# Will this change to a Trainium2 kernel pass its check?

The kernel runs 3 model parts in a row (loftr, citri, dsdec) on the 8 cores of one Trainium2 chip. It is written with Tile and Bass and kept as a source tree under src/, which a build step joins into one file. The check builds it, runs it in the instruction-level simulator with the race detector on, and compares the outputs with a reference. The source before the change passes.

## The change

~~~diff
--- a/src/citri/taps.py
+++ b/src/citri/taps.py
@@ -3,12 +3,18 @@
 from src.common.sync import Section
 def diag(k, c):
     return k["diag_a" if c < 2 else "diag_b"][:, c % 2]
-def run(k):
-    with Section(k, "citri_taps", pool="ident taps diag_a diag_b") as s:
-        shape = [128, TAPS, 2, 128]
-        for c in range(HALF):
-            taps = k["taps"][:, :].rearrange("p (j h c) -> p j h c", j=TAPS, h=2)[:, :, :, c:c + 1]
-            s.pool(k.nc.gpsimd.tensor_tensor(diag(k, c).rearrange("p j (h e) -> p j h e", h=2),
-                                             k["ident"][:, :].unsqueeze(1).unsqueeze(1).to_broadcast(shape),
-                                             taps.to_broadcast(shape), ALU.mult))
+def by_pool(k, c):
+    with Section(k, f"citri_taps{c}", pool="ident taps " + ("diag_a" if c < 2 else "diag_b")) as s:
+        shape = [128, TAPS, 128]
+        for h in range(2):
+            taps = k["taps"][:, :].rearrange("p (j h c) -> p j h c", j=TAPS, h=2)[:, :, h, c:c + 1]
+            s.pool(k.nc.gpsimd.tensor_tensor(diag(k, c)[:, :, 128 * h:128 * h + 128],
+                                             k["ident"][:, :].unsqueeze(1).to_broadcast(shape), taps.to_broadcast(shape), ALU.mult))
+def by_dve(k, s, c):
+    for j in range(TAPS):
+        for h in range(2):
+            tap = 8 * j + HALF * h + c
+            m = k.nc.vector.tensor_scalar(diag(k, c)[:, j, 128 * h:128 * h + 128], k["ident"][:, :], k["taps"][:, tap:tap + 1],
+                                          None, ALU.mult)
+    return s.dve(m)
 
--- a/src/common/sync.py
+++ b/src/common/sync.py
@@ -17,6 +17,7 @@
             assert all(e in self.uses for e in ENGINES if self.count[e]), "an engine's tensors are not listed"
         return self.guard.__exit__(*error)
     def early(self, mark, names):
+        mark = (self.k.lines.get(mark[0], mark[0]), mark[1]) if isinstance(mark[0], str) else mark
         self.done.setdefault(mark, []).extend(self.k[n][:] for n in names.split())
     def _mark(self, engine, inst):
         self.count[engine] += 1
--- a/src/common/vectors.py
+++ b/src/common/vectors.py
@@ -1,6 +1,6 @@
 from src.common.arena import Slot
 from src.common.names import BF16, F32
-from src.common.sync import Section, wait
+from src.common.sync import wait
 EARLY = {"loftr_g_a": 4, "loftr_b_a": 4, "loftr_b_q": 4, "loftr_g_m": 4, "loftr_b_m": 4, "loftr_b_mup": 8}
 LATE = {"citri_g_a0": 8, "citri_b_a0": 8, "citri_b_up0": 16, "citri_b_down0": 8, "citri_b_sq0": 1, "dsdec_g_a": 16,
         "dsdec_g_m": 16, "spare": 1}
@@ -11,11 +11,11 @@
         ("citri_b_down0", 512), ("citri_b_ex0", 0), ("citri_b_ex0", 512)]
 def slots():
     return [
-        Slot("vec_rows", (128, 128), BF16, "const", 2816, "load", "taps"),
+        Slot("vec_rows", (128, 128), BF16, "const", 2816, "load", "keys"),
         Slot("tap_rows", (128, 128), BF16, "const", 3072, "load", "taps"),
         Slot("vecs", (128, FIRST), F32, "const", 3328, "load", "end"),
         Slot("vecs2", (128, COUNT - FIRST), F32, "const", 3456, "load", "end"),
-        Slot("taps", (128, TAPS), F32, "const", 3776, "load", "taps"),
+        Slot("taps", (128, TAPS), F32, "const", 3776, "load", "mlp"),
         Slot("bias", (8, 512), BF16, "const", 4160, "load", "end"),
     ]
 def of(k, name, i=0, count=1):
@@ -42,9 +42,9 @@
             for r in which]
 def taps(k):
     return [("tap_rows", k["tap_rows"][0:TAPS, :], k.ins["citri_taps0"][:, :].rearrange("j (c e) -> (j c) e", e=128))]
-def turn(k, name, rows, source, out, first, bank):
+def turn(k, s, rows, source, out, first, bank, *ready):
     nc, turned = k.nc, k.bank16(bank)
-    with Section(k, name, pe=f"{source} ident b{bank}", dve=f"{out} b{bank}") as s:
-        wait(nc.vector, s.pe(nc.tensor.transpose(turned[:, 0:rows], k[source][0:rows, :], k["ident"][0:rows, 0:rows])))
-        s.dve(nc.vector.tensor_copy(k[out][:, :], turned[:, first:rows]))
+    wait(nc.tensor, *ready)
+    wait(nc.vector, s.pe(nc.tensor.transpose(turned[:, 0:rows], k[source][0:rows, :], k["ident"][0:rows, 0:rows])))
+    return s.dve(nc.vector.tensor_copy(k[out][:, :], turned[:, first:rows]))
 
--- a/src/dsdec/cache.py
+++ b/src/dsdec/cache.py
@@ -2,10 +2,10 @@
 from src.dsdec.config import LATC, OWN_HEADS, PASTC, ROT, SEQS
 BANK = {"dve": 6, "act": 7}
 PIECES = [(b, c) for b in range(SEQS) for c in range(0, LATC, 2)] + [(b, LATC) for b in range(0, SEQS, 2)]
-def piece(k, s, i, engine, last=()):
+def piece(k, s, i, engine, last=(), bank=None):
     nc, (b, c) = k.nc, PIECES[i]
     rows = ROT if c == LATC else 128
-    ps = k.bank16(BANK[engine])[0:rows, :].rearrange("p (x s e) -> p x s e", x=2, s=PASTC)
+    ps = k.bank16(bank or BANK[engine])[0:rows, :].rearrange("p (x s e) -> p x s e", x=2, s=PASTC)
     wait(nc.tensor, *last)
     for x in range(2):
         for n in range(PASTC):
@@ -24,6 +24,7 @@
     for n, i in enumerate(numbers):
         engine = engines[n % len(engines)]
         last[engine] = piece(k, s, i, engine, last[engine])
+    return last
 def touched(numbers, engines=("act", "dve")):
     out = {"pe": {"ident"}}
     for n, i in enumerate(numbers):
--- a/src/loftr/attn_out.py
+++ b/src/loftr/attn_out.py
@@ -4,13 +4,15 @@
 from src.loftr.config import CHUNKS, ROWS, SIDE
 TILES = {"a": (0, ROWS), "b": (ROWS, SIDE)}
 BANKS = {"a": 4, "b": 5}
-def run(k, s, mixed, low, high):
-    nc, done = k.nc, {}
-    wait(nc.tensor, low, high)
+def start(k, *ready):
+    nc = k.nc
+    wait(nc.tensor, *ready)
     for t, (_, rows) in TILES.items():
         out = k.bank(BANKS[t])[0:rows, :]
         add_bias(k, out, "loftr_b_o", rows=rows)
         nc.tensor.matmul(out, k["ident"][0:rows, 0:rows], k["x" + t][0:rows, :], start=False, stop=False)
+def run(k, s, mixed, meanwhile):
+    nc, done = k.nc, {}
     for t, (first, rows) in TILES.items():
         out = k.bank(BANKS[t])[0:rows, :]
         for c in range(CHUNKS):
@@ -20,9 +22,11 @@
         done[t] = s.pe(m)
     a, b = norm_in.normed(k, s, k.bank(BANKS["a"]), k.bank(BANKS["b"])[0:SIDE, :], k["x2na"][:, :], k["x2nb"][0:SIDE, :],
                           (done["a"],), (done["b"],))
+    meanwhile()
+    h2 = norm_in.turned(k, s, k["x2na"], k["x2nb"], k["h2T"], "loftr_g_m", "loftr_b_m", (0, 1), a, b)
     for t, ready in (("a", a), ("b", b)):
         rows = TILES[t][1]
         wait(nc.scalar, ready)
-        s.act(nc.scalar.copy(k["x2" + t][0:rows, :], k.bank(BANKS[t])[0:rows, :]))
-    return norm_in.turned(k, s, k["x2na"], k["x2nb"], k["h2T"], "loftr_g_m", "loftr_b_m", (0, 1), a, b)
+        m = s.act(nc.scalar.copy(k["x2" + t][0:rows, :], k.bank(BANKS[t])[0:rows, :]))
+    return h2, m
 
--- a/src/loftr/keys.py
+++ b/src/loftr/keys.py
@@ -11,11 +11,12 @@
     for c in range(CHUNKS):
         m = k.nc.tensor.matmul(out, k["hT"][:, c, first:first + rows], weight[:, c, :], start=False, stop=c == CHUNKS - 1)
     return s.pe(m)
-def run(k, s, ready):
-    nc = k.nc
+def biases(k):
     for what, bank in BANKS.items():
         rows = TILES[what[1]][1]
         add_bias(k, k.bank(bank)[0:rows, :], "loftr_b_" + what[0], rows=rows)
+def run(k, s, ready):
+    nc = k.nc
     done = {what: project(k, s, what, ready if what == "ka" else ()) for what in BANKS}
     low, expd, key = {}, {}, {}
     for t, (_, rows) in TILES.items():
--- a/src/loftr/load.py
+++ b/src/loftr/load.py
@@ -10,7 +10,7 @@
     return [(n, k[n][:, :, :], k.ins["loftr_" + n][:, :].rearrange("(c p) n -> p c n", p=128)) for n in slots]
 def fills(k):
     nc = k.nc
-    nc.gpsimd.memset(k["sbd"][:, :, :], 0.0)
+    nc.gpsimd.memset(k["sx"][:, :, :], 0.0)
     nc.gpsimd.memset(k["vxa"][:, :, 64:65], 1.0)
     nc.gpsimd.memset(k["vxb"][:, :, 64:65], 1.0)
 
--- a/src/loftr/mix.py
+++ b/src/loftr/mix.py
@@ -1,27 +1,50 @@
 from src.common.names import ALU
 from src.common.sync import wait
-from src.loftr.config import CHUNKS, TOKENS
-DEN, NUM = (0, 1), (2, 3)
-def run(k, s, ks, low, high):
-    nc, done = k.nc, {}
-    view = {b: k.bank(b)[:, 0:2 * TOKENS].rearrange("p (c t) -> p c t", c=2) for b in DEN + NUM}
-    wait(nc.tensor, ks)
-    for banks, weight in ((DEN, "ksbd"), (NUM, "sbd")):
-        for i in range(CHUNKS):
-            m = nc.tensor.matmul(view[banks[i // 2]][:, i % 2, :], k[weight][:, i, :], k["qT"][:, i, :], start=True, stop=True)
-            if i % 2:
-                done[banks[i // 2]] = s.pe(m)
-        wait(nc.tensor, low, high)
-    v, inverse, marks = nc.vector, [], []
+from src.loftr.config import CHUNKS, HEAD, ROWS, SIDE, TOKENS
+TILES = {"a": (0, ROWS, (0, 1)), "b": (ROWS, SIDE, (2, 3))}
+DEN, TURN = 5, (6, 0)
+def denominators(k, s, ready):
+    nc, v, marks = k.nc, k.nc.vector, {}
+    wait(nc.tensor, *ready)
+    for n, (t, (first, rows, _)) in enumerate(TILES.items()):
+        for c in range(CHUNKS):
+            m = nc.tensor.matmul(k.bank(DEN)[0:rows, 8 * n + 2 * c:8 * n + 2 * c + 2], k["qT"][:, c, first:first + rows],
+                                 k["sx"][:, c, HEAD::HEAD + 1], start=True, stop=True)
+        marks[t] = s.pe(m)
+    wait(v, marks["b"])
+    for n, (t, (_, rows, _)) in enumerate(TILES.items()):
+        marks[t] = s.dve(v.tensor_scalar(k["inv"][0:rows, n, :], k.bank(DEN)[0:rows, 8 * n:8 * n + 8], 1e-6, None, ALU.add))
+    for n, (t, (_, rows, _)) in enumerate(TILES.items()):
+        wait(v, marks[t])
+        marks[t] = s.dve(v.reciprocal(k["inv"][0:rows, n, :], k["inv"][0:rows, n, :]))
+    return marks
+def run(k, s, ready, meanwhile):
+    nc, v, done = k.nc, k.nc.vector, {}
+    inverse = denominators(k, s, ready)
+    for t, (first, rows, banks) in TILES.items():
+        for c in range(CHUNKS):
+            m = nc.tensor.matmul(k.bank(banks[c // 2])[0:rows, 130 * (c % 2):130 * (c % 2) + 130], k["qT"][:, c, first:first + rows],
+                                 k["sx"][:, c, :], start=True, stop=True)
+            if c % 2:
+                done[t, c // 2] = s.pe(m)
     for half in range(2):
-        part = slice(2 * half, 2 * half + 2)
-        wait(v, done[DEN[half]])
-        m = s.dve(v.tensor_scalar(k["num"][:, part, :], view[DEN[half]], 1e-6, None, ALU.add))
-        wait(v, m)
-        inverse.append(s.dve(v.reciprocal(k["num"][:, part, :], k["num"][:, part, :])))
-    for half in range(2):
-        part = slice(2 * half, 2 * half + 2)
-        wait(v, done[NUM[half]], inverse[half])
-        marks.append(s.dve(v.tensor_tensor(k["mixT"][:, part, :], view[NUM[half]], k["num"][:, part, :], ALU.mult)))
+        for n, (t, (_, rows, banks)) in enumerate(TILES.items()):
+            num = k.bank(banks[half])[0:rows, 0:260].rearrange("p (h n) -> p h n", n=HEAD + 1)[:, :, 0:HEAD]
+            inv = k["inv"][0:rows, n, 4 * half:4 * half + 4].unsqueeze(2).to_broadcast([rows, 4, HEAD])
+            wait(v, done[t, half], inverse[t])
+            out = k["mix" + t][0:rows, 256 * half:256 * half + 256].rearrange("p (h n) -> p h n", n=HEAD)
+            done[t, half] = s.dve(v.tensor_tensor(out, num, inv, ALU.mult))
+    meanwhile()
+    marks = []
+    for half, bank in enumerate(TURN):
+        ps = k.bank16(bank)[:, 0:2 * TOKENS].rearrange("p (c t) -> p c t", c=2)
+        wait(nc.tensor, done["a", half], done["b", half])
+        for c in range(2):
+            cols = slice(256 * half + 128 * c, 256 * half + 128 * c + 128)
+            nc.tensor.transpose(ps[:, c, 0:ROWS], k["mixa"][:, cols], k["ident"][:, :])
+            m = nc.tensor.transpose(ps[:, c, ROWS:TOKENS], k["mixb"][0:SIDE, cols], k["ident"][0:SIDE, 0:SIDE])
+        m, out = s.pe(m), k["mixT"][:, 2 * half:2 * half + 2, :]
+        wait(nc.scalar if half else v, m)
+        marks.append(s.act(nc.scalar.copy(out, ps)) if half else s.dve(v.tensor_copy(out, ps)))
     return marks
 
--- a/src/loftr/mlp.py
+++ b/src/loftr/mlp.py
@@ -3,8 +3,8 @@
 from src.common.vectors import add_bias, of
 from src.loftr.attn_out import TILES
 from src.loftr.config import CHUNKS, HIDDEN, TOKENS
-UP = (2, 3, 6, 7)
-DOWN = {("a", 0): 0, ("a", 1): 1, ("b", 0): 4, ("b", 1): 5}
+UP = (2, 3, 6, 0)
+DOWN = {("a", 0): 1, ("b", 0): 4, ("a", 1): 5, ("b", 1): 7}
 def up(k, s, ready):
     nc, marks = k.nc, []
     wait(nc.tensor, *ready)
@@ -19,7 +19,8 @@
                 marks.append(s.act(nc.scalar.activation(k["hidT"][:, h, :], out[:, h % 2, :], ACT.Gelu_apprx_tanh,
                                                         bias=of(k, "loftr_b_mup", h))))
     return marks
-def biases(k):
+def biases(k, *ready):
+    wait(k.nc.tensor, *ready)
     for (t, half), bank in DOWN.items():
         rows = TILES[t][1]
         add_bias(k, k.bank(bank)[0:rows, 0:256], "loftr_b_mdown", rows=rows, cols=slice(256 * half, 256 * half + 256))
--- a/src/loftr/norm_in.py
+++ b/src/loftr/norm_in.py
@@ -24,7 +24,8 @@
         affine = turn.affine_act if c > 1 else turn.affine_dve
         marks.append(affine(k, s, out[:, c, :], views[c // 2][:, c % 2, :], of(k, gain, c), of(k, bias, c)))
     return marks[1], marks[3]
-def run(k, s):
+def run(k, s, *vectors):
     a, b = normed(k, s, k["xa"][:, :], k["xb"][0:SIDE, :], k["xna"][:, :], k["xnb"][0:SIDE, :])
+    wait(k.nc.scalar, *vectors)
     return turned(k, s, k["xna"], k["xnb"], k["hT"], "loftr_g_a", "loftr_b_a", (0, 1), a, b)
 
--- a/src/loftr/plan.py
+++ b/src/loftr/plan.py
@@ -12,8 +12,7 @@
         Slot("qT", (128, CHUNKS, TOKENS), BF16, w, 5472, "query", "mix"),
         Slot("part", (128, LAND), BF16, w, 6848, "keys", "state"),
         Slot("land_state", (128, 8, LAND), BF16, w, 7392, "load", "state"),
-        Slot("sbd", (128, CHUNKS, 128), BF16, w, 11552, "load", "mix"),
-        Slot("ksbd", (128, CHUNKS, 128), BF16, w, 12576, "state", "mix"),
+        Slot("sx", (128, CHUNKS, 130), BF16, w, 11552, "load", "mix"),
         Slot("vxa", (128, HEADS, 65), BF16, w, 13600, "load", "keys"),
         Slot("vxb", (128, HEADS, 65), BF16, w, 14656, "load", "keys"),
         Slot("ka", (128, 512), BF16, w, 15712, "keys", "keys"),
@@ -27,7 +26,9 @@
         Slot("keb", (128, 512), BF16, w, 28352, "keys", "keys"),
         Slot("qm", (128, CHUNKS, TOKENS), F32, w, 23232, "query", "query"),
         Slot("qe", (128, CHUNKS, TOKENS), BF16, w, 25984, "query", "query"),
-        Slot("num", (128, CHUNKS, TOKENS), F32, w, 23232, "mix", "mix"),
+        Slot("mixa", (128, 512), BF16, w, 23232, "mix", "mix"),
+        Slot("mixb", (128, 512), BF16, w, 24256, "mix", "mix"),
+        Slot("inv", (128, 2, HEADS), F32, w, 25280, "mix", "mix"),
         Slot("b_q1", (128, 4), F32, w, 29376, "load", "query"),
         Slot("stats", (128, 12), F32, w, 29440, "norm_in", "mlp"),
         Slot("stat_a", (128, 2), F32, w, 29504, "norm_in", "mlp"),
--- a/src/loftr/run.py
+++ b/src/loftr/run.py
@@ -1,39 +1,59 @@
-from src.citri import conv
-from src.common import warm
+from src.citri import conv, taps
+from src.common import vectors, warm
 from src.common.names import ACT
 from src.common.sync import Section
+from src.dsdec import cache
 from src.loftr import attn_out, handover, keys, mix, mlp, norm_in, query, state
 def front(k):
-    with Section(k, "loftr_front", pe="xna xnb hT ident pick bias w_k w_v ka kb vxa vxb b0 b1 b2 b3 b4 b5",
+    with Section(k, "loftr_front",
+                 pe="vec_rows tap_rows xna xnb hT ident pick bias w_k w_v ka kb vxa vxb b0 b1 b2 b3 b4 b5 b6 b7",
                  act="primed half hT vecs kma kea kmb keb vxa part b1 b4",
-                 dve="xa xb stats statsb stat_a stat_b xna xnb vecs hT kma kmb kea keb ka kb vxb part b0 b2 b3 b5",
+                 dve="xa xb stats statsb stat_a stat_b xna xnb vecs vecs2 taps hT kma kmb kea keb ka kb vxb part b0 b2 b3 b5 b6 b7",
                  pool="stat_a stat_b half") as s:
         warm.prime(k, s, ACT.Exp)
-        keys.run(k, s, norm_in.run(k, s))
+        early = vectors.turn(k, s, vectors.FIRST, "vec_rows", "vecs", 0, 7)
+        warm.spin(k, 8, bank=6)
+        ready = norm_in.run(k, s, early)
+        keys.biases(k)
+        s.early(vectors.turn(k, s, vectors.TAPS, "tap_rows", "taps", 0, 6), "taps")
+        vectors.turn(k, s, vectors.COUNT, "vec_rows", "vecs2", vectors.FIRST, 7, early)
+        keys.run(k, s, ready)
 def queries(k):
     with Section(k, "loftr_query", pe="hT w_q b2 b3", act="qm qe primed half", dve="vecs b_q1 qm qe qT b2 b3") as s:
         query.run(k, s)
         warm.prime(k, s, ACT.Gelu_apprx_tanh)
 def middle(k):
     with Section(k, "loftr_middle",
-                 pe="land_state ident ksbd sbd qT mixT w_o xa xb pick bias x2na x2nb h2T w_mup hidT w_mdown xT_lo xT_hi "
-                    "diag_a diag_b un b0 b1 b2 b3 b4 b5 b6 b7",
-                 act="sbd x2a x2b vecs h2T hidT xT_hi edges cstat un hTc vecs2 b1 b2 b3 b4 b5 b6 b7",
-                 dve="pairs ksbd sbd num mixT stats statsb stat_a stat_b x2na x2nb vecs h2T x2a x2b xT_lo edges "
+                 pe="land_state ident sx qT mixa mixb mixT xa xb pick bias x2na x2nb h2T hidT xT_lo xT_hi un lat3 lat4 lat5 "
+                    "b0 b1 b2 b3 b4 b5 b6 b7",
+                 act="sx mixT x2a x2b vecs h2T hidT xT_hi edges cstat un hTc vecs2 latT b0 b1 b2 b3 b4 b5 b6 b7",
+                 dve="sx inv mixa mixb mixT stats statsb stat_a stat_b x2na x2nb vecs h2T x2a x2b ident taps diag_a xT_lo edges "
                      "cstats cstat un hTc vecs2 b0 b1 b2 b3 b4 b5 b6 b7",
                  pool="stat_a stat_b cstat half") as s:
-        marks = state.run(k, s)
-        h2 = attn_out.run(k, s, mix.run(k, s, *marks), *marks[1:])
+        state_in = state.run(k, s)
+        pieces = []
+        def piece(*numbers, bank=None):
+            for i in numbers:
+                pieces.append(cache.piece(k, s, i, "act", pieces[-1] if pieces else (), bank))
+        mixed = mix.run(k, s, state_in, lambda: (attn_out.start(k, *state_in), piece(7)))
+        h2, x2 = attn_out.run(k, s, mixed, lambda: piece(8, 9))
         hidden = mlp.up(k, s, h2)
-        mlp.biases(k)
+        taps.by_dve(k, s, 0)
+        diag = taps.by_dve(k, s, 1)
+        mlp.biases(k, x2)
         y = {("a", 0): mlp.down(k, s, "a", 0, hidden), ("b", 0): mlp.down(k, s, "b", 0), ("a", 1): mlp.down(k, s, "a", 1)}
         _, low = handover.run(k, s, 0, y["a", 0], y["b", 0])
         y["b", 1] = mlp.down(k, s, "b", 1)
-        conv.convolve(k, s, 0, low)
+        s.early(("pe", s.count["pe"]), "w_o w_mup w_mdown")
+        conv.convolve(k, s, 0, low, diag)
         turned, high = handover.run(k, s, 1, y["a", 1], y["b", 1])
         first = conv.convolve(k, s, 1)
+        s.early(first, "diag_a")
         conv.convolve(k, s, 2, high)
-        conv.turned(k, s, *conv.normed(k, s, first, conv.convolve(k, s, 3)))
+        last = conv.convolve(k, s, 3)
+        s.early(last, "diag_b")
+        piece(10, bank=5)
+        conv.turned(k, s, *conv.normed(k, s, first, last))
         for mark in (turned, y["b", 1]):
             s.early(mark, "y0a y0b")
 
--- a/src/loftr/state.py
+++ b/src/loftr/state.py
@@ -1,23 +1,15 @@
-from src.common.names import ALU
 from src.common.sync import wait
 from src.loftr.config import CHUNKS, LAND
-BANK_STATE, BANK_KEYS = 4, 5
+BANK = 4
 def run(k, s):
-    nc, land = k.nc, k["land_state"]
-    keys = k.bank(BANK_KEYS)[:, 0:CHUNKS]
+    nc = k.nc
+    out = k.bank(BANK)[:, 0:LAND]
     for r in range(8):
-        m = nc.tensor.matmul(keys, k["ident"][:, :], land[:, r, 64::65], start=r == 0, stop=r == 7)
-    wait(nc.vector, s.pe(m))
-    ks = s.dve(nc.vector.tensor_tensor(k["ksbd"][:, :, :], keys.unsqueeze(2).to_broadcast([128, CHUNKS, 128]),
-                                       k["pairs"][:, :].unsqueeze(1).to_broadcast([128, CHUNKS, 128]), ALU.mult))
-    state = k.bank(BANK_STATE)[:, 0:LAND]
-    for r in range(8):
-        m = nc.tensor.matmul(state, k["ident"][:, :], land[:, r, :], start=r == 0, stop=r == 7)
+        m = nc.tensor.matmul(out, k["ident"][:, :], k["land_state"][:, r, :], start=r == 0, stop=r == 7)
     m = s.pe(m)
-    state = state.rearrange("p (c n) -> p c n", c=CHUNKS)
+    out = out.rearrange("p (c n) -> p c n", c=CHUNKS)
     wait(nc.scalar, m)
-    low = s.act(nc.scalar.copy(k["sbd"][0:64, :, 0:64], state[0:64, :, 0:64]))
+    low = s.act(nc.scalar.copy(k["sx"][0:64, :, 0:65], out[0:64]))
     wait(nc.vector, m)
-    high = s.dve(nc.vector.tensor_copy(k["sbd"][64:128, :, 64:128], state[64:128, :, 0:64]))
-    return ks, low, high
+    return low, s.dve(nc.vector.tensor_copy(k["sx"][64:128, :, 65:130], out[64:128]))
 
--- a/src/schedule.py
+++ b/src/schedule.py
@@ -23,14 +23,14 @@
     own, side = loftr_load.rows(k)
     k.stream.group("rows_own", nc.sync, own)
     k.stream.group("rows_side", nc.sync, side)
-    k.stream.group("vectors_early", nc.scalar, vectors.rows(k, vectors.EARLY))
-    k.stream.group("bias_early", nc.scalar, vectors.bias_rows(k, range(4)))
+    k.stream.group("vectors_early", nc.scalar, vectors.rows(k, vectors.EARLY) + vectors.bias_rows(k, range(4)))
     k.stream.group("taps", nc.scalar, vectors.taps(k))
-    k.stream.run("stream_loftr", loftr_load.weights(k, "w_k", "w_v", "w_q", "w_o"))
+    k.stream.group("vectors_late", nc.scalar, vectors.rows(k, vectors.LATE) + vectors.bias_rows(k, range(4, 8)))
+    lat = dsdec_load.cache(k)
+    k.stream.run("stream_loftr", loftr_load.weights(k, "w_k", "w_v", "w_q") + lat[0:3] + loftr_load.weights(k, "w_o") + lat[3:4])
     k.stream.group("tables", nc.sync, consts.rest(k, table) + dsdec_load.constants(k))
-    k.stream.run("stream_cache", dsdec_load.cache(k))
-    k.stream.run("stream_loftr2", loftr_load.weights(k, "w_mup", "w_mdown"))
-    k.stream.run("stream_citri", citri_load.weights(k))
+    k.stream.run("stream_loftr2", loftr_load.weights(k, "w_mup") + lat[4:6] + loftr_load.weights(k, "w_mdown"))
+    k.stream.run("stream_citri", citri_load.weights(k) + lat[6:])
     loftr_load.fills(k)
 def stacked(nc, name, rows, cols):
     return nc.dram_tensor(name, [8, rows, cols], BF16)
@@ -49,15 +49,12 @@
             last_layer(k)
 def first_layers(k):
     loads(k)
-    vectors.turn(k, "turn_early", vectors.FIRST, "vec_rows", "vecs", 0, 7)
     loftr.front(k)
+    taps.by_pool(k, 2)
     gather(k, 0, k["land_state"][:, :, :], k["part"][:, :])
-    k.stream.group("vectors_late", k.nc.scalar, vectors.rows(k, vectors.LATE) + vectors.bias_rows(k, range(4, 8)))
+    taps.by_pool(k, 3)
     loftr.queries(k)
-    vectors.turn(k, "turn_taps", vectors.TAPS, "tap_rows", "taps", 0, 5)
-    vectors.turn(k, "turn_late", vectors.COUNT, "vec_rows", "vecs2", vectors.FIRST, 5)
-    taps.run(k)
-    dsdec.turn_cache(k, "cache_a", range(0, 4))
+    dsdec.turn_cache(k, "cache_a", range(0, 7))
     loftr.middle(k)
     rows_to_first(k, 2, [(k.rows0, k["y0a"][:, :]), (k.tail0, k["y0b"][0:32, :])])
     for odd in range(2):
@@ -65,12 +62,12 @@
     rows_from_first(k, 1, k["x48"][:, :], k["y0p"][64:112, :])
     k.stream.run("stream_dsdec", dsdec_load.early(k))
     citri.hidden(k)
-    gather(k, 3, k["land_hsum"][:, :, :], k["hsum"][:, :], last=True)
+    gather(k, 3, k["land_hsum"][:, :, :], k["hsum"][:, :])
     k.stream.run("stream_late", citri_load.scale(k) + dsdec_load.late(k))
     rows_from_first(k, 4, k["y48"][:, :], k["yb"][64:112, :], last=True)
 def last_layer(k):
     dsdec.fill(k, "hT1", "msg_q", "q32", "p32")
-    dsdec.turn_cache(k, "cache_b", range(4, 15))
+    dsdec.turn_cache(k, "cache_b", range(11, 15))
     dsdec.turn_uk(k)
     dsdec.query(k)
     scatter(k, 0, k["land_q"][:, :, :], k["msg_q"][:, :, :])
~~~

## Review

The diff moves tap products, vector turns and cache pieces into other sections and replaces sbd, ksbd and num by sx, mixa, mixb and inv. What does early() of Section in src/common/sync.py record, and how do mark and wait turn into semaphore values?

~~~text
$ cat -n src/common/sync.py | sed -n '1,35p'
1	ENGINES = ("pe", "act", "dve", "pool")
2	def lines(tc):
3	    return {e: tc.alloc_semaphore(f"line_{e}") for e in ENGINES}
4	class Section:
5	    def __init__(self, k, name, **uses):
6	        self.k, self.uses, self.done = k, uses, {}
7	        self.count = dict.fromkeys(ENGINES, 0)
8	        self.guard = k.tc.tile_critical(name=name, done=self.done)
9	    def __enter__(self):
10	        self.guard.__enter__()
11	        return self
12	    def __exit__(self, *error):
13	        if error[0] is None:
14	            for e, names in self.uses.items():
15	                assert self.count[e], f"{e} has no mark"
16	                self.early((self.k.lines[e], self.count[e]), names)
17	            assert all(e in self.uses for e in ENGINES if self.count[e]), "an engine's tensors are not listed"
18	        return self.guard.__exit__(*error)
19	    def early(self, mark, names):
20	        self.done.setdefault(mark, []).extend(self.k[n][:] for n in names.split())
21	    def _mark(self, engine, inst):
22	        self.count[engine] += 1
23	        inst.then_inc(self.k.lines[engine], 1)
24	        return self.k.lines[engine], self.count[engine]
25	    def pe(self, inst):
26	        return self._mark("pe", inst)
27	    def act(self, inst):
28	        return self._mark("act", inst)
29	    def dve(self, inst):
30	        return self._mark("dve", inst)
31	    def pool(self, inst):
32	        return self._mark("pool", inst)
33	def wait(engine, *marks):
34	    for sem, count in marks:
35	        engine.wait_ge(sem, count)
~~~

Those lines showed that Section releases the listed names at the final count per engine. Which latent tiles and banks do the cache pieces 0 to 10 read and write?

~~~text
$ cat -n src/dsdec/cache.py | sed -n '1,44p'
1	from src.common.sync import wait
2	from src.dsdec.config import LATC, OWN_HEADS, PASTC, ROT, SEQS
3	BANK = {"dve": 6, "act": 7}
4	PIECES = [(b, c) for b in range(SEQS) for c in range(0, LATC, 2)] + [(b, LATC) for b in range(0, SEQS, 2)]
5	def piece(k, s, i, engine, last=()):
6	    nc, (b, c) = k.nc, PIECES[i]
7	    rows = ROT if c == LATC else 128
8	    ps = k.bank16(BANK[engine])[0:rows, :].rearrange("p (x s e) -> p x s e", x=2, s=PASTC)
9	    wait(nc.tensor, *last)
10	    for x in range(2):
11	        for n in range(PASTC):
12	            source = k["rot"][:, b + x, n, :] if c == LATC else k[f"lat{b}"][:, n, 128 * (c + x):128 * (c + x) + 128]
13	            m = nc.tensor.transpose(ps[:, x, n, :], source, k["ident"][:, :])
14	    m = s.pe(m)
15	    out = k["rotT"][:, b:b + 2, :] if c == LATC else k["latT"][:, b, c:c + 2, :]
16	    ps = ps.rearrange("p x s e -> p x (s e)")
17	    if engine == "act":
18	        wait(nc.scalar, m)
19	        return (s.act(nc.scalar.copy(out, ps)),)
20	    wait(nc.vector, m)
21	    return (s.dve(nc.vector.tensor_copy(out, ps)),)
22	def pieces(k, s, numbers, engines=("act", "dve")):
23	    last = dict.fromkeys(engines, ())
24	    for n, i in enumerate(numbers):
25	        engine = engines[n % len(engines)]
26	        last[engine] = piece(k, s, i, engine, last[engine])
27	def touched(numbers, engines=("act", "dve")):
28	    out = {"pe": {"ident"}}
29	    for n, i in enumerate(numbers):
30	        (b, c), engine = PIECES[i], engines[n % len(engines)]
31	        out["pe"] |= {"rot" if c == LATC else f"lat{b}", f"b{BANK[engine]}"}
32	        out.setdefault(engine, set()).update({"rotT" if c == LATC else "latT", f"b{BANK[engine]}"})
33	    return {engine: " ".join(sorted(names)) for engine, names in out.items()}
34	def keys_up(k, s):
35	    nc, marks = k.nc, []
36	    for h in range(OWN_HEADS):
37	        ps = k.bank16(BANK["act"] - h)[:, 0:512]
38	        for c in range(LATC):
39	            m = nc.tensor.transpose(ps[:, 128 * c:128 * c + 128], k["w_uk"][:, c, h, :], k["ident"][:, :])
40	        marks.append(s.pe(m))
41	    wait(nc.scalar, marks[1])
42	    s.act(nc.scalar.copy(k["ukT"][:, 0, :], k.bank16(BANK["act"])[:, 0:512]))
43	    wait(nc.vector, marks[1])
44	    s.dve(nc.vector.tensor_copy(k["ukT"][:, 1, :], k.bank16(BANK["act"] - 1)[:, 0:512]))
~~~

Piece 10 in bank 5 waits on the previous act copy alone, so the bank 5 readers before it must be found; pieces 7 to 9 use bank 7 on act. How do mlp.up, mlp.biases and mlp.down write the banks of UP and DOWN, and on which marks?

~~~text
$ cat -n src/loftr/mlp.py | sed -n '1,34p'
1	from src.common.names import ACT, ALU
2	from src.common.sync import wait
3	from src.common.vectors import add_bias, of
4	from src.loftr.attn_out import TILES
5	from src.loftr.config import CHUNKS, HIDDEN, TOKENS
6	UP = (2, 3, 6, 7)
7	DOWN = {("a", 0): 0, ("a", 1): 1, ("b", 0): 4, ("b", 1): 5}
8	def up(k, s, ready):
9	    nc, marks = k.nc, []
10	    wait(nc.tensor, *ready)
11	    for i in range(HIDDEN):
12	        out = k.bank(UP[i // 2])[:, 0:2 * TOKENS].rearrange("p (c t) -> p c t", c=2)
13	        for j in range(CHUNKS):
14	            m = nc.tensor.matmul(out[:, i % 2, :], k["w_mup"][:, j, 128 * i:128 * i + 128], k["h2T"][:, j, :], start=j == 0,
15	                                 stop=j == CHUNKS - 1, skip_group_check=True)
16	        if i % 2:
17	            wait(nc.scalar, s.pe(m))
18	            for h in (i - 1, i):
19	                marks.append(s.act(nc.scalar.activation(k["hidT"][:, h, :], out[:, h % 2, :], ACT.Gelu_apprx_tanh,
20	                                                        bias=of(k, "loftr_b_mup", h))))
21	    return marks
22	def biases(k):
23	    for (t, half), bank in DOWN.items():
24	        rows = TILES[t][1]
25	        add_bias(k, k.bank(bank)[0:rows, 0:256], "loftr_b_mdown", rows=rows, cols=slice(256 * half, 256 * half + 256))
26	def down(k, s, t, half, hidden=()):
27	    nc, (first, rows) = k.nc, TILES[t]
28	    out, cols = k.bank(DOWN[t, half])[0:rows, 0:256], slice(256 * half, 256 * half + 256)
29	    for i in range(HIDDEN):
30	        wait(nc.tensor, *hidden[i:i + 1])
31	        m = nc.tensor.matmul(out, k["hidT"][:, i, first:first + rows], k["w_mdown"][:, i, cols], start=False,
32	                             stop=i == HIDDEN - 1)
33	    wait(nc.vector, s.pe(m))
34	    return s.dve(nc.vector.tensor_tensor(k["y0" + t][0:rows, cols], out, k["x2" + t][0:rows, cols], ALU.add))
~~~

The bank 5 question of piece 10 also needs the later steps of the middle section. Which banks does src/citri/conv.py write and read in convolve, normed and turned, and which marks order them?

~~~text
$ cat -n src/citri/conv.py | sed -n '1,37p'
1	from src.citri.config import CHUNKS, EPS, ROWS, TAPS, chunk
2	from src.citri.taps import diag
3	from src.common import norms, turn
4	from src.common.names import ACT, ALU
5	from src.common.sync import wait
6	from src.common.vectors import of
7	BANKS, TURNED = (6, 7), (0, 1)
8	def convolve(k, s, c, *ready):
9	    nc, out = k.nc, k.bank(BANKS[c // 2])[:, 256 * (c % 2):256 * (c % 2) + 256]
10	    x = k["xT_hi" if c > 1 else "xT_lo"][:, c % 2, :]
11	    wait(nc.tensor, *ready)
12	    for j in range(TAPS):
13	        m = nc.tensor.matmul(out, x[:, j:j + ROWS], diag(k, c)[:, j, :], start=j == 0, stop=j == TAPS - 1, skip_group_check=True)
14	    return s.pe(m)
15	def normed(k, s, low, high):
16	    nc, stat = k.nc, k["cstat"]
17	    root = norms.statistics(k, s, [k.bank(b) for b in BANKS], k["cstats"], stat[:, 0:2], EPS, [(low,), (high,)])
18	    wait(nc.vector, root)
19	    shift = s.dve(nc.vector.tensor_scalar(stat[:, 2:3], stat[:, 0:1], stat[:, 1:2], -1.0, ALU.mult, ALU.mult))
20	    rows = [k["un"][:, 4 * i:4 * i + 4, :].rearrange("p c e -> p (c e)") for i in range(2)]
21	    a = norms.centre(k, s, rows[0], k.bank(BANKS[0]), stat)
22	    wait(nc.scalar, shift)
23	    b = s.act(nc.scalar.activation(rows[1], k.bank(BANKS[1]), ACT.Identity, bias=stat[:, 2:3], scale=stat[:, 1:2]))
24	    return a, b
25	def turned(k, s, *ready):
26	    nc = k.nc
27	    for half, bank in enumerate(TURNED):
28	        ps = k.bank16(bank)[:, 0:512].rearrange("p (c t) -> p c t", c=4)
29	        wait(nc.tensor, ready[half])
30	        for q in range(4):
31	            m = nc.tensor.transpose(ps[:, q, :], k["un"][:, 4 * half + q, :], k["ident"][:, :])
32	        wait(nc.scalar if half else nc.vector, s.pe(m))
33	        affine = turn.affine_act if half else turn.affine_dve
34	        for q in range(4):
35	            i = chunk(4 * half + q)
36	            affine(k, s, k["hTc"][:, i, :], ps[:, q, :], of(k, "citri_g_a0", i), of(k, "citri_b_a0", i))
37	    assert CHUNKS == 8
~~~

In mlp.down DVE reads the DOWN banks (mlp.py line 34), and the diff calls handover.run before conv.convolve. Which banks and engines does src/loftr/handover.py use, and on which marks?

~~~text
$ cat -n src/loftr/handover.py | sed -n '1,24p'
1	from src.common.names import ACT, ALU
2	from src.common.sync import wait
3	from src.loftr.config import HALO, ROWS, SIDE, TAIL
4	BANKS = (2, 3)
5	def run(k, s, half, *ready):
6	    nc, xT = k.nc, k["xT_hi" if half else "xT_lo"]
7	    left, right = ROWS + TAIL, ROWS + TAIL + HALO
8	    ps = k.bank16(BANKS[half])[:, 0:512].rearrange("p (c t) -> p c t", c=2)
9	    wait(nc.tensor, *ready)
10	    for c in range(2):
11	        cols = slice(128 * (2 * half + c), 128 * (2 * half + c) + 128)
12	        nc.tensor.transpose(ps[:, c, 0:ROWS], k["y0a"][:, cols], k["ident"][:, :])
13	        m = nc.tensor.transpose(ps[:, c, ROWS:ROWS + SIDE], k["y0b"][0:SIDE, cols], k["ident"][0:SIDE, 0:SIDE])
14	    turned = s.pe(m)
15	    moves = ((xT[:, :, HALO:HALO + ROWS], ps[:, :, 0:ROWS], 1.0),
16	             (xT[:, :, 0:HALO], ps[:, :, left:left + HALO], k["edges"][:, 0:1]),
17	             (xT[:, :, HALO + ROWS:], ps[:, :, right:right + HALO], k["edges"][:, 1:2]))
18	    wait(nc.scalar if half else nc.vector, turned)
19	    for out, source, keep in moves:
20	        if half:
21	            m = s.act(nc.scalar.activation(out, source, ACT.Copy, scale=keep))
22	        else:
23	            m = s.dve(nc.vector.tensor_scalar(out, source, keep, None, ALU.mult))
24	    return turned, m
~~~

From mlp.biases on, banks 1, 4, 5 and 7 close: handover 1 has PE wait for y a1 and y b1 before convolve 2 and piece 10, and x2 covers biases. Section opens a tile_critical with its done marks; where do the pages in docs/ describe tile_critical and its done argument?

~~~text
$ grep -rnE 'done=|`done`|tile_critical' docs
(library or docs, not printed)
~~~

The search pointed to docs/trainium-docs/programming-models/02-tile.md lines 118 to 160 as part of the section on critical sections, which says that a tile listed in done= under several keys finishes when all are reached. What must done cover?

~~~text
$ cat -n docs/trainium-docs/programming-models/02-tile.md | sed -n '116,168p'
(library or docs, not printed)
~~~

In the diff DEN is bank 5, DVE reads it in denominators, and attn_out.start writes bank 5 after waiting on state_in alone. Does add_bias write the bank with start set, and how does turn work?

~~~text
$ cat -n src/common/vectors.py | sed -n '1,49p'
1	from src.common.arena import Slot
2	from src.common.names import BF16, F32
3	from src.common.sync import Section, wait
4	EARLY = {"loftr_g_a": 4, "loftr_b_a": 4, "loftr_b_q": 4, "loftr_g_m": 4, "loftr_b_m": 4, "loftr_b_mup": 8}
5	LATE = {"citri_g_a0": 8, "citri_b_a0": 8, "citri_b_up0": 16, "citri_b_down0": 8, "citri_b_sq0": 1, "dsdec_g_a": 16,
6	        "dsdec_g_m": 16, "spare": 1}
7	ROWS = EARLY | LATE
8	FIRST, COUNT = sum(EARLY.values()), sum(ROWS.values())
9	TAPS = 11 * 8
10	BIAS = [("loftr_b_k", 0), ("loftr_b_v", 0), ("loftr_b_o", 0), ("loftr_b_mdown", 0), ("citri_b_down0", 0),
11	        ("citri_b_down0", 512), ("citri_b_ex0", 0), ("citri_b_ex0", 512)]
12	def slots():
13	    return [
14	        Slot("vec_rows", (128, 128), BF16, "const", 2816, "load", "taps"),
15	        Slot("tap_rows", (128, 128), BF16, "const", 3072, "load", "taps"),
16	        Slot("vecs", (128, FIRST), F32, "const", 3328, "load", "end"),
17	        Slot("vecs2", (128, COUNT - FIRST), F32, "const", 3456, "load", "end"),
18	        Slot("taps", (128, TAPS), F32, "const", 3776, "load", "taps"),
19	        Slot("bias", (8, 512), BF16, "const", 4160, "load", "end"),
20	    ]
21	def of(k, name, i=0, count=1):
22	    at = i
23	    for n, rows in ROWS.items():
24	        if n == name:
25	            break
26	        at += rows
27	    tile, at = ("vecs", at) if name in EARLY else ("vecs2", at - FIRST)
28	    return k[tile][:, at:at + count]
29	def add_bias(k, out, name, i=0, rows=128, cols=slice(0, 512)):
30	    r = BIAS.index((name, 512 * i))
31	    loaded = 4 if r < 4 else 8
32	    return k.nc.tensor.matmul(out, k["pick"][0:loaded, r, 0:rows], k["bias"][0:loaded, cols], start=True, stop=False)
33	def rows(k, names):
34	    out = []
35	    for name in names:
36	        at = sum(list(ROWS.values())[:list(ROWS).index(name)])
37	        source = k.ins["citri_b_sq0" if name == "spare" else name][:].rearrange("(r c) -> r c", c=128)
38	        out.append(("vec_rows", k["vec_rows"][at:at + ROWS[name], :], source))
39	    return out
40	def bias_rows(k, which):
41	    return [("bias", k["bias"][r:r + 1, :], k.ins[BIAS[r][0]][BIAS[r][1]:BIAS[r][1] + 512].rearrange("(r c) -> r c", r=1))
42	            for r in which]
43	def taps(k):
44	    return [("tap_rows", k["tap_rows"][0:TAPS, :], k.ins["citri_taps0"][:, :].rearrange("j (c e) -> (j c) e", e=128))]
45	def turn(k, name, rows, source, out, first, bank):
46	    nc, turned = k.nc, k.bank16(bank)
47	    with Section(k, name, pe=f"{source} ident b{bank}", dve=f"{out} b{bank}") as s:
48	        wait(nc.vector, s.pe(nc.tensor.transpose(turned[:, 0:rows], k[source][0:rows, :], k["ident"][0:rows, 0:rows])))
49	        s.dve(nc.vector.tensor_copy(k[out][:, :], turned[:, first:rows]))
~~~

Line 32 of vectors.py shows add_bias as a matmul with start=True over 512 columns, so attn_out.start overwrites bank 5 while DVE may still read the denominators. What do the pages say about the race detector and PSUM?

~~~text
$ grep -rnE '[Rr]ace detect|race_detect|happens-before|detect_race' docs
(library or docs, not printed)
~~~

The search pointed to docs/trainium-docs/memories/02-psum.md line 206: unordered accesses of two engines to one bank and quadrant are reported whatever their bytes, so bank 5 weighs most. Where does PE wait for the mixed marks in src/loftr/attn_out.py, and do the bank numbers there agree with the diff?

~~~text
$ cat -n src/loftr/attn_out.py | sed -n '1,27p'
1	from src.common.sync import wait
2	from src.common.vectors import add_bias
3	from src.loftr import norm_in
4	from src.loftr.config import CHUNKS, ROWS, SIDE
5	TILES = {"a": (0, ROWS), "b": (ROWS, SIDE)}
6	BANKS = {"a": 4, "b": 5}
7	def run(k, s, mixed, low, high):
8	    nc, done = k.nc, {}
9	    wait(nc.tensor, low, high)
10	    for t, (_, rows) in TILES.items():
11	        out = k.bank(BANKS[t])[0:rows, :]
12	        add_bias(k, out, "loftr_b_o", rows=rows)
13	        nc.tensor.matmul(out, k["ident"][0:rows, 0:rows], k["x" + t][0:rows, :], start=False, stop=False)
14	    for t, (first, rows) in TILES.items():
15	        out = k.bank(BANKS[t])[0:rows, :]
16	        for c in range(CHUNKS):
17	            if t == "a" and c % 2 == 0:
18	                wait(nc.tensor, mixed[c // 2])
19	            m = nc.tensor.matmul(out, k["mixT"][:, c, first:first + rows], k["w_o"][:, c, :], start=False, stop=c == CHUNKS - 1)
20	        done[t] = s.pe(m)
21	    a, b = norm_in.normed(k, s, k.bank(BANKS["a"]), k.bank(BANKS["b"])[0:SIDE, :], k["x2na"][:, :], k["x2nb"][0:SIDE, :],
22	                          (done["a"],), (done["b"],))
23	    for t, ready in (("a", a), ("b", b)):
24	        rows = TILES[t][1]
25	        wait(nc.scalar, ready)
26	        s.act(nc.scalar.copy(k["x2" + t][0:rows, :], k.bank(BANKS[t])[0:rows, :]))
27	    return norm_in.turned(k, s, k["x2na"], k["x2nb"], k["h2T"], "loftr_g_m", "loftr_b_m", (0, 1), a, b)
~~~

attn_out waits for mixed just at line 18, after the bias lines. The earlier search pointed to 02-psum.md line 206; when would bank 5 be reported?

~~~text
$ cat -n docs/trainium-docs/memories/02-psum.md | sed -n '183,212p'
(library or docs, not printed)
~~~

The page showed that unordered accesses of two engines to one PSUM bank and quadrant raise PsumBankConflict. Bank 5 fits: no PE wait separates the DVE read of the denominators from attn_out.start. Does the check on the changed kernel report bank 5?

## Verdict

1. The change computes denominators in bank 5 (DEN) and starts the attention output, also in bank 5 (attn_out.py line 6), in mix's meanwhile().
2. Before, attn_out.run began after mix, with denominators in banks 0 and 1.
3. Now DVE reads bank 5 with tensor_scalar after marks["b"]. PE issues the numerator matmuls without a wait, then attn_out.start waits only on state_in, whose marks precede the denominators. add_bias (vectors.py line 32, start=True) then overwrites bank 5. The PE wait on done["a", half] and done["b", half] stands after meanwhile(). Tile puts no wait between two instructions of one body (02-tile.md line 118), so nothing orders this read and overwrite. 02-psum.md line 206 says that the detector reports this. It weighs most and should fire.
4. Bank 7 in front: the second turn waits on early. Banks 1, 4, 5 and 7 in mlp: x2 covers biases. Piece 10 in bank 5 follows the wait for y["a", 1] in handover 1. Closed.
5. Weights: the PE mark after y["b", 1] covers w_o, w_mup and w_mdown; first and last cover diag_a and diag_b. Closed.

Forecast: data race.

## The check

~~~text
tile_stack_loftr_citri_dsdec.py: 47 modules, 1623 lines
E   concourse.bass_interp.WorkerRaceCondition: Worker process crashed during simulation: 1 (exit code 1), 2 (exit code 1), 3 (exit code 1), 4 (exit code 1), 5 (exit code 1), 6 (exit code 1), 7 (exit code 1), 8 (exit code 1)
E   Worker 1 raised bass_rust.PsumBankConflict: PSUM bank conflict (core 0): PE WRITE(bank5) and the earlier DVE READ(bank5) both use PSUM bank 5, partitions 0-31, and nothing orders them: the earlier instruction is DVE instruction #36 and engine PE is only synchronized with DVE instructions through #34. Two engines may not access one 2048-byte PSUM bank within the same 32-partition quadrant at the same time, reads included and whether or not their bytes overlap (here partitions 0-41 on DVE and 0-41 on PE): the bank is one single-ported RAM per partition and the hardware does not arbitrate. On trn2 the NEFF runs to completion and NRT reports TRAINIUM_NC_ERROR_TYPE_PSUM_COLLISION (NRT_EXEC_COMPLETED_WITH_ERR, code 1004), a colliding read can return corrupted data and a colliding Activation or DVE write is mostly dropped; measured for every pairing of a PE write, an Activation read or write and a DVE read or write in one block, clean across quadrants and across banks. Order the two with a semaphore wait, or put them on different banks. (neuron-cc's scheduler fences such pairs, in a pas
E   Prior Instruction I-668 : DVE TensorScalarPtr out=[dt.float32@timed_kernel/inv_134_set+8:[[16, 42], [1, 8]]] in=[dt.float32@bank5_set+8:[[512, 42], [1, 8]], 0.000001] op0=AluOpType.add reverse0=False op1=AluOpType.bypass reverse1=False apply_transpose=False is_tensor_scalar_addr=False is_scalar_tensor_tensor=False is_tensor_tensor_scan=False negate_second_output=False  update:S[line_dve]++1 layer=timed_kernel
E   Current Instruction I-697 :  PE Matmult out=[dt.float32@bank5_set:[[512, 42], [1, 512]]] in=[dt.bfloat16@timed_kernel/bias_109_set:[[512, 4], [1, 512]], dt.bfloat16@timed_kernel/pick_96_set+256:[[1024, 4], [1, 42]]] start_tensor_calc=True stop_tensor_calc=False tile_size=(32, 64) tile_position=(0, 0)  layer=timed_kernel
E   Prior READ AP: PhysicalAccessPattern(ap=[[512, 42], [1, 8]], offset=8, dtype=dt.float32, dynamic_ap_info=None, memref='bank5', memsetref='bank5_set', shape_register=None, bass_ap=None)
E   Current WRITE AP: PhysicalAccessPattern(ap=[[512, 42], [1, 512]], offset=0, dtype=dt.float32, dynamic_ap_info=None, memref='bank5', memsetref='bank5_set', shape_register=None, bass_ap=None)
E   Prior Instruction Traceback:
E     File "test_sim_stack_loftr_citri_dsdec.py", line 1161, in test_tile_stack_loftr_citri_dsdec
E       _rtest()
E     File "test_sim_stack_loftr_citri_dsdec.py", line 867, in test_tile_stack_loftr_citri_dsdec
E       _ret = tile_stack_loftr_citri_dsdec_kernel(tc, ins, outs)
E     File "src/main.py:17, in tile_stack_loftr_citri_dsdec_kernel
E       schedule__run(common_kernel__Kernel(tc, ins, outs, schedule__slots(), schedule__ORDER))
E     File "src/schedule.py:46, in schedule__run
E       schedule__first_layers(k)
E     File "src/schedule.py:58, in schedule__first_layers
E       loftr_run__middle(k)
E     File "src/loftr/run.py:38, in loftr_run__middle
E       mixed = loftr_mix__run(k, s, state_in, lambda: (loftr_attn_out__start(k, *state_in), piece(7)))
E     File "src/loftr/mix.py:23, in loftr_mix__run
E       inverse = loftr_mix__denominators(k, s, ready)
E     File "src/loftr/mix.py:16, in loftr_mix__denominators
E       marks[t] = s.dve(v.tensor_scalar(k["inv"][0:rows, n, :], k.bank(loftr_mix__DEN)[0:rows, 8 * n:8 * n + 8], 1e-6, None, common_names__ALU.add))
E   Current Instruction Traceback:
E     File "test_sim_stack_loftr_citri_dsdec.py", line 1161, in test_tile_stack_loftr_citri_dsdec
E       _rtest()
E     File "test_sim_stack_loftr_citri_dsdec.py", line 867, in test_tile_stack_loftr_citri_dsdec
E       _ret = tile_stack_loftr_citri_dsdec_kernel(tc, ins, outs)
E     File "src/main.py:17, in tile_stack_loftr_citri_dsdec_kernel
E       schedule__run(common_kernel__Kernel(tc, ins, outs, schedule__slots(), schedule__ORDER))
E     File "src/schedule.py:46, in schedule__run
E       schedule__first_layers(k)
E     File "src/schedule.py:58, in schedule__first_layers
E       loftr_run__middle(k)
E     File "src/loftr/run.py:38, in loftr_run__middle
E       mixed = loftr_mix__run(k, s, state_in, lambda: (loftr_attn_out__start(k, *state_in), piece(7)))
E     File "src/loftr/mix.py:37, in loftr_mix__run
E       meanwhile()
E     File "src/loftr/run.py:38, in <lambda>
E       mixed = loftr_mix__run(k, s, state_in, lambda: (loftr_attn_out__start(k, *state_in), piece(7)))
...
E       common_vectors__add_bias(k, out, "loftr_b_o", rows=rows)
E     File "src/common/vectors.py:32, in common_vectors__add_bias
E       return k.nc.tensor.matmul(out, k["pick"][0:loaded, r, 0:rows], k["bias"][0:loaded, cols], start=True, stop=False)
E   (The other workers' errors are in this exception's `raised`, and on stderr.)
1 failed
~~~

## Finding the cause

The check reported bank 5 as a PsumBankConflict: PE is ordered with DVE through instruction 34 while the read is 36. The cause lies in src/loftr/mix.py and src/loftr/attn_out.py. Does a PE wait on the later inverse mark, placed before meanwhile(), make the check pass?

PsumBankConflict names the DVE read of bank 5 at src/loftr/mix.py line 16, the tensor_scalar of denominators for tile b (42 partitions, columns 8 to 15), and the PE write of bank 5 by add_bias (src/common/vectors.py line 32, start=True). The change set DEN to 5 and let meanwhile() at mix.py line 37 run attn_out.start, whose bank for tile b is also 5. start waits on state_in, marks that precede the denominators, so PE is ordered with DVE through instruction 34 while the read is 36. The numerator matmuls add no PE wait, and the wait on done stands behind meanwhile(). Before the change the denominators lay in banks 0 and 1. The mark inverse["b"] comes from the last reciprocal, which waits for that tensor_scalar.

~~~diff
--- a/src/loftr/mix.py
+++ b/src/loftr/mix.py
@@ -34,6 +34,7 @@
             wait(v, done[t, half], inverse[t])
             out = k["mix" + t][0:rows, 256 * half:256 * half + 256].rearrange("p (h n) -> p h n", n=HEAD)
             done[t, half] = s.dve(v.tensor_tensor(out, num, inv, ALU.mult))
+    wait(nc.tensor, inverse["b"])
     meanwhile()
     marks = []
     for half, bank in enumerate(TURN):
~~~

The bank 5 conflict should disappear, because PE follows both denominator reads before attn_out.start. The DVE mark does not depend on later PE work, so no cycle arises. The check likely passes; what comes after gather 3 is the main remaining doubt.

~~~text
tile_stack_loftr_citri_dsdec.py: 47 modules, 1624 lines
Relative error of output 0 in the simulator: 2.714e-03
Relative error of output 1 in the simulator: 3.326e-03
Relative error of output 2 in the simulator: 4.638e-03
1 passed
~~~

## Why

The changed kernel fails in src/loftr/mix.py: DEN is bank 5, the bank that src/loftr/attn_out.py uses for tile b. DVE reads the denominators there at mix.py line 16. At line 37 meanwhile() runs attn_out.start, whose add_bias matmul overwrites bank 5 with start=True. PE had waited on state_in, marks given before that read; its wait on done came after meanwhile(). The run raised PsumBankConflict: the read is DVE instruction 36, and PE was synchronized through 34. Adding wait(nc.tensor, inverse["b"]) before meanwhile() was the single edit, and that run passed.

Across these versions, the loftr_b_o bias write into bank 5 held where PE had first waited on a DVE mark from the bank's preceding DVE read or later (ks before the change, inverse["b"] after the fix), and failed where the marks PE had waited on preceded that read.

Read before the verdict: src/common/sync.py:1-35, src/dsdec/cache.py:1-44, src/loftr/mlp.py:1-34, src/citri/conv.py:1-37, src/loftr/handover.py:1-24, docs/trainium-docs/programming-models/02-tile.md:116-168, src/common/vectors.py:1-49, src/loftr/attn_out.py:1-27, docs/trainium-docs/memories/02-psum.md:183-212.
